# Will this change to a Trainium2 kernel pass its check?

The kernel runs 3 model parts in a row (starcoder3, gmlpb, pe) on the 8 cores of one Trainium2 chip. It is written with Tile and Bass and kept as a source tree under src/, which a build step joins into one file. The check builds it, runs it in the instruction-level simulator with the race detector on, and compares the outputs with a reference. The source before the change passes.

## The change

~~~diff
--- a/src/star/qkv.py
+++ b/src/star/qkv.py
@@ -5,6 +5,7 @@
 from src.common.plan import region
 from src.common.vectors import col
 from src.star.config import N, SCALE, T, PASSES
+HALVES = (1, 2)
 def place(s):
     g = s.g
     s.q, s.k, s.vT, s.v = (g.take(n, sh) for n, sh in (("q", [128, 3, T]), ("k", [128, T]), ("vT", [128, T]), ("v", [128, 5, 128])))
@@ -14,16 +15,16 @@
     s.x2s = region(s, "G", at).take("x2s", [80, 8, 384])
     c = region(s, "B", 18432)
     s.wkv_own = c.take("wkv_own", [128, 24, 64])
-    s.kv_own = [c.take(f"kv_own{p}", [128, n // 2]) for p, (_, n) in enumerate(PASSES)]
-    s.kv_all = [c.take(f"kv_all{p}", [128, 2, 2, n // 2]) for p, (_, n) in enumerate(PASSES)]
+    s.kv_own = [c.take(f"kv_own{p}", [64 * h, n // h]) for p, ((_, n), h) in enumerate(zip(PASSES, HALVES))]
+    s.kv_all = [c.take(f"kv_all{p}", [128, 2, h, n // h]) for p, ((_, n), h) in enumerate(zip(PASSES, HALVES))]
 def own_weights(s):
     s.dve.wait(*s.m["wkv"])
     for i, w in enumerate((s.wk, s.wv)):
         s.m["wkv_own"] = s.dve.mark(s.dve.e.tensor_copy(s.wkv_own[:, :, 32 * i : 32 * i + 32], w))
 def _kv(s, p, k, ps):
-    n = PASSES[p][1] // 2
+    n = PASSES[p][1] // HALVES[p]
     w = s.wkv_own[:, k]
-    for h in range(2):
+    for h in range(HALVES[p]):
         last = s.pe.e.matmul(ps[64 * h : 64 * h + 64, :n], lhsT=w, rhs=s.hT[p][:, k, h * n : (h + 1) * n], start=k == 0, stop=k == 23)
     return last
 def chunk(s, p, k, accs):
@@ -52,13 +53,13 @@
     s.m[("kv", p) if j is None else ("acc", p, j)] = pe.mark(last)
     yield i, ps
 def send_kv(s, p, i, ps, ring):
-    n = PASSES[p][1] // 2
+    n = PASSES[p][1] // HALVES[p]
     s.dve.wait(s.m["kv", p])
-    mark = s.dve.mark(s.dve.e.tensor_copy(s.kv_own[p], ps[:, :n]))
+    mark = s.dve.mark(s.dve.e.tensor_copy(s.kv_own[p], ps[: 64 * HALVES[p], :n]))
     ring.give(i, mark)
     def parts_of(rank):
         to = slice(32 * (rank % 4), 32 * (rank % 4) + 32)
-        return [(s.kv_all[p][to, v, h], s.kv_own[p][64 * h + 32 * v : 64 * h + 32 * v + 32, :]) for v in range(2) for h in range(2)]
+        return [(s.kv_all[p][to, v, h], s.kv_own[p][64 * h + 32 * v : 64 * h + 32 * v + 32, :]) for v in range(2) for h in range(HALVES[p])]
     s.m["kv_all", p] = s.exchange.to_group(f"kv{p}", parts_of, [mark])
     s.m["kv_read", p] = s.exchange.read
 def receive_kv(s, p):
~~~

## Review

The diff gives pass 0 one half and pass 1 two halves for kv_own and kv_all, in src/star/qkv.py. Which lines read kv_all after the exchange, and do they still assume two halves per pass?

~~~text
$ cat -n src/star/qkv.py | sed -n '1,80p'
1	from src.common import rope
2	from src.common.banks import half
3	from src.common.clock import Ring
4	from src.common.kit import F32, ALU, ACT
5	from src.common.plan import region
6	from src.common.vectors import col
7	from src.star.config import N, SCALE, T, PASSES
8	def place(s):
9	    g = s.g
10	    s.q, s.k, s.vT, s.v = (g.take(n, sh) for n, sh in (("q", [128, 3, T]), ("k", [128, T]), ("vT", [128, T]), ("v", [128, 5, 128])))
11	    at = g.at_ - g.first
12	    s.rope_s = Ring([g.take(f"rope_s{i}", [128, 384]) for i in range(4)])
13	    s.rope_a, s.rope_b = (Ring([g.take(f"rope_{n}{i}", [128, 384]) for i in range(2)]) for n in "ab")
14	    s.x2s = region(s, "G", at).take("x2s", [80, 8, 384])
15	    c = region(s, "B", 18432)
16	    s.wkv_own = c.take("wkv_own", [128, 24, 64])
17	    s.kv_own = [c.take(f"kv_own{p}", [128, n // 2]) for p, (_, n) in enumerate(PASSES)]
18	    s.kv_all = [c.take(f"kv_all{p}", [128, 2, 2, n // 2]) for p, (_, n) in enumerate(PASSES)]
19	def own_weights(s):
20	    s.dve.wait(*s.m["wkv"])
21	    for i, w in enumerate((s.wk, s.wv)):
22	        s.m["wkv_own"] = s.dve.mark(s.dve.e.tensor_copy(s.wkv_own[:, :, 32 * i : 32 * i + 32], w))
23	def _kv(s, p, k, ps):
24	    n = PASSES[p][1] // 2
25	    w = s.wkv_own[:, k]
26	    for h in range(2):
27	        last = s.pe.e.matmul(ps[64 * h : 64 * h + 64, :n], lhsT=w, rhs=s.hT[p][:, k, h * n : (h + 1) * n], start=k == 0, stop=k == 23)
28	    return last
29	def chunk(s, p, k, accs):
30	    pe = s.pe
31	    pe.wait(s.m["h", p][k], s.m["wkv_own"], s.m["wq"][k])
32	    n = PASSES[p][1]
33	    last = _kv(s, p, k, accs[3][1])
34	    if k == 23:
35	        s.m["kv", p] = pe.mark(last)
36	    for j in range(3):
37	        last = pe.e.matmul(accs[j][1][:, :n], lhsT=s.wq[:, k, j * 128 : (j + 1) * 128], rhs=s.hT[p][:, k], start=k == 0, stop=k == 23)
38	        if k == 23:
39	            s.m["acc", p, j] = pe.mark(last)
40	def block(s, p, j, ring):
41	    pe = s.pe
42	    n = PASSES[p][1]
43	    i, ps = ring.take(pe)
44	    for k in range(24):
45	        pe.wait(s.m["h", p][k])
46	        if j is None:
47	            last = _kv(s, p, k, ps)
48	        else:
49	            last = pe.e.matmul(ps[:, :n], lhsT=s.wq[:, k, j * 128 : (j + 1) * 128], rhs=s.hT[p][:, k], start=k == 0, stop=k == 23)
50	        if j is not None and k % 8 == 7 and k < 23:
51	            yield
52	    s.m[("kv", p) if j is None else ("acc", p, j)] = pe.mark(last)
53	    yield i, ps
54	def send_kv(s, p, i, ps, ring):
55	    n = PASSES[p][1] // 2
56	    s.dve.wait(s.m["kv", p])
57	    mark = s.dve.mark(s.dve.e.tensor_copy(s.kv_own[p], ps[:, :n]))
58	    ring.give(i, mark)
59	    def parts_of(rank):
60	        to = slice(32 * (rank % 4), 32 * (rank % 4) + 32)
61	        return [(s.kv_all[p][to, v, h], s.kv_own[p][64 * h + 32 * v : 64 * h + 32 * v + 32, :]) for v in range(2) for h in range(2)]
62	    s.m["kv_all", p] = s.exchange.to_group(f"kv{p}", parts_of, [mark])
63	    s.m["kv_read", p] = s.exchange.read
64	def receive_kv(s, p):
65	    act, (t0, n) = s.act, PASSES[p]
66	    act.wait(s.m["kv_all", p], s.m["vec"])
67	    whole = s.kv_all[p].rearrange("p v h t -> p v (h t)")
68	    slot, k = s.rope_s.take(act)
69	    mark = act.mark(act.e.activation(k[:, :n], whole[:, 0], ACT.Identity, bias=col(s, N + "b_k"), scale=1.0))
70	    s.m["raw_qk", p, None] = (slot, k, mark)
71	    s.m["vT", p] = act.mark(act.e.activation(s.vT[:, t0 : t0 + n], whole[:, 1], ACT.Identity, bias=col(s, N + "b_v"), scale=1.0))
72	def evacuate(s, p, j, i, ps, ring):
73	    n, act = PASSES[p][1], s.act
74	    act.wait(s.m["acc", p, j], s.m["vec"])
75	    slot, q = s.rope_s.take(act)
76	    mark = act.mark(act.e.activation(q[:, :n], ps[:, :n], ACT.Identity, bias=s.bq_scaled[:, j : j + 1], scale=SCALE))
77	    ring.give(i, mark)
78	    s.m["raw_qk", p, j] = (slot, q, mark)
79	def rotate(s, p, j, ring):
80	    slot, q, mark = s.m["raw_qk", p, j]
~~~

receive_kv at qkv.py 67 rearranges v h t generically, so a half count of one still yields a row of n. Open hazards: region B layout growth, PSUM bank limits for n of pass 0, exchange semaphore counts with two parts instead of four, readers of kv_own and kv_all elsewhere. Where do PASSES, kv_own, kv_all and kv_read occur?

~~~text
$ grep -rnE 'PASSES|kv_own|kv_all|kv_read|to_group|"kv"|send_kv|HALVES' src
src/common/exchange.py:38:    def to_group(self, name, parts_of, after=()):
src/star/config.py:6:PASSES = (A, B)
src/star/order.py:59:    qkv.send_kv(s, 0, *accs[3], B(3))
src/star/order.py:66:    qkv.send_kv(s, 1, *next(qkv.block(s, 1, None, accs)), accs)
src/star/order.py:130:    down.load(s, [s.m["h2", 4], *s.m["mixall_read"], *(s.m["acc", 1, j] for j in range(3)), s.m["vT", 1], s.m["kv_read", 1]])
src/star/qkv.py:7:from src.star.config import N, SCALE, T, PASSES
src/star/qkv.py:16:    s.wkv_own = c.take("wkv_own", [128, 24, 64])
src/star/qkv.py:17:    s.kv_own = [c.take(f"kv_own{p}", [128, n // 2]) for p, (_, n) in enumerate(PASSES)]
src/star/qkv.py:18:    s.kv_all = [c.take(f"kv_all{p}", [128, 2, 2, n // 2]) for p, (_, n) in enumerate(PASSES)]
src/star/qkv.py:22:        s.m["wkv_own"] = s.dve.mark(s.dve.e.tensor_copy(s.wkv_own[:, :, 32 * i : 32 * i + 32], w))
src/star/qkv.py:24:    n = PASSES[p][1] // 2
src/star/qkv.py:25:    w = s.wkv_own[:, k]
src/star/qkv.py:31:    pe.wait(s.m["h", p][k], s.m["wkv_own"], s.m["wq"][k])
src/star/qkv.py:32:    n = PASSES[p][1]
src/star/qkv.py:35:        s.m["kv", p] = pe.mark(last)
src/star/qkv.py:42:    n = PASSES[p][1]
src/star/qkv.py:52:    s.m[("kv", p) if j is None else ("acc", p, j)] = pe.mark(last)
src/star/qkv.py:54:def send_kv(s, p, i, ps, ring):
src/star/qkv.py:55:    n = PASSES[p][1] // 2
src/star/qkv.py:56:    s.dve.wait(s.m["kv", p])
src/star/qkv.py:57:    mark = s.dve.mark(s.dve.e.tensor_copy(s.kv_own[p], ps[:, :n]))
src/star/qkv.py:61:        return [(s.kv_all[p][to, v, h], s.kv_own[p][64 * h + 32 * v : 64 * h + 32 * v + 32, :]) for v in range(2) for h in range(2)]
src/star/qkv.py:62:    s.m["kv_all", p] = s.exchange.to_group(f"kv{p}", parts_of, [mark])
src/star/qkv.py:63:    s.m["kv_read", p] = s.exchange.read
src/star/qkv.py:65:    act, (t0, n) = s.act, PASSES[p]
src/star/qkv.py:66:    act.wait(s.m["kv_all", p], s.m["vec"])
src/star/qkv.py:67:    whole = s.kv_all[p].rearrange("p v h t -> p v (h t)")
src/star/qkv.py:73:    n, act = PASSES[p][1], s.act
src/star/qkv.py:81:    t0, n = PASSES[p]
~~~

The diff changes the shape of two tiles in region B from offset 18432 on, kv_own0 and kv_all0; kv_all0 keeps its bytes per partition, but the fewer and wider rows of kv_own0 may move what follows. Which tiles are placed in region B, and what other regions exist with offsets?

~~~text
$ grep -rnE 'region\(|def region|def take|at_\b' src
src/pe/plan.py:7:    f, a, c, b = region(s, "F"), region(s, "A"), region(s, "C", 6144), region(s, "B")
src/pe/plan.py:22:    s.ejunk = region(s, "F", 24 * 1024 + 1792).take("ejunk", [128, 128])
src/pe/plan.py:24:    s.elm = region(s, "E", 28672).take("elm", [48, D])
src/pe/plan.py:25:    s.ebo = region(s, "F", 24 * 1024 + 1536).take("ebo", [1, 128])
src/pe/plan.py:28:    g = region(s, "G", 2304, 4864)
src/pe/plan.py:31:    q = region(s, "G", s.xown_byte, s.xown_byte + 4096)
src/pe/plan.py:32:    r = region(s, "G", s.xown_byte + 8192, s.q_byte)
src/pe/plan.py:33:    s.ewide = [r.take("ewide0", [128, TILES, 128]), region(s, "A", 30592).take("ewide1", [128, TILES, 128])]
src/pe/plan.py:36:    s.etmp = Ring([region(s, "A", 3072 * i).take(f"etmp{i}", [128, 2, T], F32) for i in range(2)])
src/pe/plan.py:37:    s.espread = region(s, "A", 17408).take("espread", [128, 2, T], F32)
src/pe/plan.py:39:    s.ehilo, s.erows = q.take("ehilo", [128, TILES, 2, 2]), region(s, "A", 14336).take("erows", [2, 2, T])
src/schedule.py:29:    g = s.g = region(s, "G")
src/schedule.py:37:    early = s.early = region(s, "B", 28 * 1024)
src/schedule.py:43:    s.q_byte = g.at_ - g.first
src/common/clock.py:30:    def take(self, clock):
src/common/arena.py:23:        self.arena, self.first, self.last, self.at_ = arena, first, last, first
src/common/arena.py:24:    def take(self, name, shape, dtype=BF):
src/common/arena.py:28:        t = self.arena.at(name, self.at_, shape, dtype)
src/common/arena.py:29:        self.at_ += (n + 31) // 32 * 32
src/common/arena.py:30:        assert self.at_ <= self.last, (name, self.at_, self.last)
src/common/arena.py:33:        self.at_ = self.first
src/common/banks.py:11:    def take(self, clock):
src/common/plan.py:12:def region(s, span, first=0, last=None):
src/gmlp/plan.py:5:    f, c, a = region(s, "F"), region(s, "C", 6144), region(s, "A")
src/gmlp/plan.py:8:    d = region(s, "D")
src/gmlp/plan.py:10:    old = region(s, "G", s.xown_byte)
src/gmlp/plan.py:19:    s.rows_a, s.rows_c = d.take("rows_a", [128, 1024]), region(s, "D", 28672).take("rows_c", [128, 1024])
src/gmlp/plan.py:20:    s.y1 = region(s, "D", 27648).take("y1", [64, 512])
src/star/down.py:8:    s.wd = region(s, "B").take("wd", [128, 6, D])
src/star/down.py:9:    e = region(s, "E")
src/star/down.py:11:    s.bd80 = region(s, "E").take("bd80", [80, D])
src/star/down.py:12:    s.part = [region(s, "E", 10240).take("part0", [128, TILES, 512]), one, e.take("part2", [128, TILES, 1536])]
src/star/down.py:13:    s.got = [region(s, "G", s.xown_byte).take("got0", [128, TILES, 512])]
src/star/down.py:14:    d = region(s, "D")
src/star/down.py:16:    s.y0 = region(s, "C").take("y0", [80, D])
src/star/first.py:7:    f, b, d = region(s, "F"), region(s, "B"), region(s, "D")
src/star/first.py:12:    s.ln_junk = region(s, "D", 18432).take("ln_junk", [128, D])
src/star/norm2.py:9:    t = region(s, "G", 2304, 2304 + 2560)
src/star/norm2.py:15:    s.h2 = region(s, "D").take("h2", [128, TILES, 8, 3, 128])
src/star/up.py:6:    s.wu = region(s, "A").take("wu", [128, 24, 768])
(49 lines in all)
~~~

The first of the two greps shows kv_read joined to down.load at order.py 130 and to_group at exchange.py 38; the second shows several region B tenants. What counts does the exchange set for each part, and do they depend on len of parts?

~~~text
$ cat -n src/common/exchange.py | sed -n '1,80p'
1	from concourse.replica_groups import CoreAddress, get_dma_mask_from_physical, logical_to_physical_core_id
2	from src.common.clock import Count
3	ALL = [list(range(8))]
4	LANES = 6
5	ROOT_TOTAL = 96
6	class Exchange:
7	    def __init__(self, tc, pool):
8	        self.tc, self.pool, self.n = tc, pool, 0
9	        self.lanes = [Count(tc, f"sent{i}") for i in range(LANES)]
10	        self.last = [None] * LANES
11	    def _lane(self):
12	        i = self.n % LANES
13	        self.n += 1
14	        self.pool.wait(self.last[i])
15	        return i, self.lanes[i]
16	    def _send(self, name, out, in_, after, sizes, **form):
17	        arrived = Count(self.tc, "x_" + name)
18	        barrier = {} if self.n else dict(bir_kernel_barrier=ALL)
19	        i, lane = self._lane()
20	        self.pool.wait(*after)
21	        self.pool.e.remote_dma_broadcast_einops(out, in_, arrived.sem, lane.sem, sizes=sizes or None, **form, **barrier)
22	        self.last[i] = self.read = lane.expect(self.pool.e.remote_dma_broadcast_local_sem_inc)
23	        return arrived.expect(16)
24	    def signal(self, name, after=()):
25	        arrived = Count(self.tc, "x_" + name)
26	        i, lane = self._lane()
27	        self.pool.wait(*after)
28	        ins = self.pool.e.remote_sem_update_broadcast(arrived.sem, lane.sem).ins
29	        self.last[i] = lane.expect(ins.local_sem_inc())
30	        return arrived.expect(ins.remote_sem_inc())
31	    def gather(self, name, out, in_, pattern, after=(), **sizes):
32	        return self._send(name, out, in_, after, sizes, repeat=pattern)
33	    def scatter(self, name, out, in_, pattern, after=(), **sizes):
34	        return self._send(name, out, in_, after, sizes, rearrange=pattern)
35	    def to_root(self, name, parts_of, after=()):
36	        n = len(parts_of(0))
37	        return self._direct(name, lambda rank: [(0, out, in_) for out, in_ in parts_of(rank)], 16 * n, ROOT_TOTAL * n, after, True)
38	    def to_group(self, name, parts_of, after=()):
39	        near = lambda rank: [(4 * (rank // 4) + r, out, in_) for out, in_ in parts_of(rank) for r in range(4)]
40	        n = 16 * len(near(0))
41	        return self._direct(name, near, n, n, after, False)
42	    def _direct(self, name, sends_of, most, total, after, to_root):
43	        arrived = Count(self.tc, "x_" + name)
44	        i, lane = self._lane()
45	        local, arrivals = {}, [0] * 8
46	        for arm in self.pool.e.switch_core_id():
47	            for count, n in after:
48	                self.pool.e.wait_ge(count.sem, n)
49	            rank, base = arm.logical % 8, arm.logical - arm.logical % 8
50	            engines = 0
51	            for to, out, in_ in sends_of(rank):
52	                phys = logical_to_physical_core_id(base + to, arm.node_id_4)
53	                peer, mask = CoreAddress.from_physical(phys), get_dma_mask_from_physical(arm.pa.phys, phys)
54	                self.pool.e.remote_dma(out, in_, arrived.sem, lane.sem, peer.pnc, peer.rid, mask)
55	                engines += mask.bit_count()
56	                if rank not in local:
57	                    arrivals[to] += mask.bit_count()
58	            local[rank] = engines
59	            if engines < most:
60	                self.pool.e.nop().then_inc(lane.sem, most - engines)
61	            if to_root and rank:
62	                self.pool.e.nop().then_inc(arrived.sem, total)
63	        assert all(a == total or not a for a in arrivals), arrivals
64	        self.last[i] = self.read = lane.expect(most)
65	        return arrived.expect(total)
~~~

The change uses lengths from PASSES in config.py. What are A and B, and T, so that the sizes can be computed?

~~~text
$ cat -n src/star/config.py | sed -n '1,30p'
1	N = "starcoder3_"
2	T, D = 640, 3072
3	TILES = 5
4	SCALE = 0.088388348
5	A, B = (0, 384), (384, 256)
6	PASSES = (A, B)
7	CHUNKS = ((0, 2), (2, 3))
~~~

Region and rounding rules decide addresses. How does arena.py place a tile and what does its assertion guard?

~~~text
$ cat -n src/common/arena.py | sed -n '1,50p'
1	from src.common.kit import BF, F32, KB
2	SBUF_BYTES = 206 * KB
3	WIDTH = {BF: 2, F32: 4}
4	class Arena:
5	    def __init__(self, nc, stack):
6	        self.nc, self.placed, self.names = nc, [], set()
7	        self.start = (nc.sbuf_base + 31) // 32 * 32
8	        self.slab = stack.enter_context(nc.sbuf_tensor("slab", [128, SBUF_BYTES // 2], BF))
9	        assert nc.sbuf_base >= self.start + SBUF_BYTES
10	        self.banks = [stack.enter_context(nc.psum_tensor(f"bank{i}", [128, 512], F32)) for i in range(8)]
11	    def at(self, name, byte, shape, dtype=BF):
12	        n = WIDTH[dtype]
13	        for s in shape[1:]:
14	            n *= s
15	        assert byte % 32 == 0 and byte + n <= SBUF_BYTES, (name, byte, n)
16	        assert name not in self.names, name
17	        self.names.add(name)
18	        t = self.nc.alloc_sbuf_tensor_at(name, list(shape), dtype, offset=self.start + byte)
19	        self.placed.append(t)
20	        return t[tuple(slice(None) for _ in shape)]
21	class Region:
22	    def __init__(self, arena, first, last):
23	        self.arena, self.first, self.last, self.at_ = arena, first, last, first
24	    def take(self, name, shape, dtype=BF):
25	        n = WIDTH[dtype]
26	        for s in shape[1:]:
27	            n *= s
28	        t = self.arena.at(name, self.at_, shape, dtype)
29	        self.at_ += (n + 31) // 32 * 32
30	        assert self.at_ <= self.last, (name, self.at_, self.last)
31	        return t
32	    def reset(self):
33	        self.at_ = self.first
~~~

PSUM accumulators are taken from rings in order.py. Which accs receive k and v of pass 0, and in what order do the blocks run?

~~~text
$ cat -n src/star/order.py | sed -n '1,75p'
1	from src.common import consts, fold, rope, vectors
2	from src.common.clock import Count
3	from src.common.kit import ACT
4	from src.gmlp import plan as gplan
5	from src.pe import plan as eplan
6	from src.star import attend, down, first, norm2, out, qkv, up
7	from src.star.config import N
8	def front(s):
9	    B = s.banks.ring
10	    s.m["eps"] = s.dve.mark(s.dve.e.memset(s.eps, 1e-5))
11	    first.load_first(s)
12	    _small_loads(s)
13	    s.preload(ACT.Sqrt)
14	    vectors.load(s)
15	    consts.build(s)
16	    fold.build(s)
17	    s.turn_ring = B(5, 6, 7)
18	    first.stats(s, 0)
19	    first.sum_on_act(s, 2)
20	    first.normalise(s, 0)
21	    first.stats(s, 1)
22	    first.squares_on_act(s, 2)
23	    wide, A, D = B(4, 5, 6, 7, 0, 1, 2, 3), s.act, s.dve
24	    first.turn(s, 0, wide)
25	    first.load_rest(s)
26	    first.normalise(s, 1)
27	    first.turn(s, 1, wide)
28	    first.copy(s, 0, (D, D, D))
29	    first.stats_from_sums(s, 2)
30	    first.normalise(s, 2)
31	    first.turn(s, 2, wide)
32	    first.copy(s, 1, (A, A, A))
33	    first.copy(s, 2, (A, D, A))
34	    qkv.own_weights(s)
35	    first.widen_gain(s)
36	    first.gain(s, 0, s.act)
37	    accs = [B(j).take(s.pe) for j in range(4)]
38	    for k in range(24):
39	        qkv.chunk(s, 0, k, accs)
40	        if k == 0:
41	            first.stats(s, 3)
42	        if k == 4:
43	            first.normalise(s, 3)
44	            first.turn(s, 3, s.turn_ring)
45	            first.copy(s, 3, (A, A, A))
46	            first.stats(s, 4)
47	        if k == 12:
48	            first.normalise(s, 4)
49	            first.turn(s, 4, s.turn_ring)
50	            first.copy(s, 4, (A, A, A))
51	            vectors.turn(s, s.turn_ring)
52	            qkv.scale_bias(s)
53	        if k == 16:
54	            s.m["tables"] = rope.tables(s, s.raw_tables, s.m["tables_raw"], 5, 64, True, s.wide, s.turn_ring, (s.cos, s.sin))
55	    out.load(s)
56	    up.load(s)
57	    s.m["rows_gone"] = [(s.dve, s.dve.n), (s.pe, s.pe.n)]
58	    first.gain(s, 1, s.dve)
59	    qkv.send_kv(s, 0, *accs[3], B(3))
60	    s.preload(ACT.Exp)
61	    for j in range(3):
62	        qkv.evacuate(s, 0, j, *accs[j], B(j))
63	        qkv.rotate(s, 0, j, s.turn_ring)
64	    accs = B(0, 1)
65	    s.score_ring, s.flip_ring, s.mix_ring = B(2, 3, 4), B(5, 6), B(7)
66	    qkv.send_kv(s, 1, *next(qkv.block(s, 1, None, accs)), accs)
67	    for part in qkv.block(s, 1, 0, accs):
68	        pass
69	    qkv.evacuate(s, 1, 0, *part, accs)
70	    qkv.rotate(s, 1, 0, s.flip_ring)
71	    qkv.receive_kv(s, 0)
72	    qkv.rotate(s, 0, None, s.flip_ring)
73	    qkv.turn_v(s, (0, 1, 2), s.flip_ring)
74	    units = _units(s)
75	    for j in (1, 2):
~~~

Placement: wd in region B starts at byte 0 (down.py 8) and order.py 130 loads it with kv_read of pass 1. Does load split wd in pieces with separate waits, so that the shifted kv tiles fall in other pieces?

~~~text
$ cat -n src/star/down.py | sed -n '1,60p'
1	from src.common.fold import fold
2	from src.common.kit import ALU, rows
3	from src.common.plan import region
4	from src.star.config import N, CHUNKS, TILES, D
5	GROUPS = ((0, 1), (1, 2), (3, 3))
6	ROWS = ((0, 1), (1, 2), (3, 2), (5, 1))
7	def place(s):
8	    s.wd = region(s, "B").take("wd", [128, 6, D])
9	    e = region(s, "E")
10	    one = e.take("part1", [128, TILES, 1024])
11	    s.bd80 = region(s, "E").take("bd80", [80, D])
12	    s.part = [region(s, "E", 10240).take("part0", [128, TILES, 512]), one, e.take("part2", [128, TILES, 1536])]
13	    s.got = [region(s, "G", s.xown_byte).take("got0", [128, TILES, 512])]
14	    d = region(s, "D")
15	    s.got += [d.take(f"got{j}", [128, TILES, 512]) for j in range(1, 6)]
16	    s.y0 = region(s, "C").take("y0", [80, D])
17	    s.all0 = [s.nc.dram_tensor(f"all0_{r}", [640, 512 * n], s.y0.dtype) for r, (_, n) in enumerate(ROWS)]
18	def load(s, after):
19	    s.m["bd80"] = s.stream.load(s.bd80, s.ins[N + "b_down"].partition_broadcast(80), after)
20	    s.m["wd"] = s.stream.slices(s.wd, rows(s.ins[N + "w_down"]), 1)
21	def send_residual(s):
22	    s.m["x2s"] = s.exchange.scatter("x2", s.x2s, s.x2, "R (S p) i f -> S (i p) R f", [s.m["x2", t] for t in range(TILES)])
23	    s.m["residual_sent"] = s.exchange.read
24	def add_bias(s):
25	    x = s.x2s.rearrange("p R f -> p (R f)")
26	    s.dve.wait(s.m["x2s"], s.m["bd80"])
27	    s.m["x2b"] = s.dve.mark(s.dve.e.tensor_tensor(x, x, s.bd80, ALU.add))
28	def partial(s, j, t, ring, clock):
29	    pe = s.pe
30	    g = next(i for i, (f, n) in enumerate(GROUPS) if f <= j < f + n)
31	    at = 512 * (j - GROUPS[g][0])
32	    c = next(i for i, (f, n) in enumerate(CHUNKS) if f <= t < f + n)
33	    b, ps = ring.take(pe)
34	    pe.wait(s.m["hid", c])
35	    for k in range(6):
36	        pe.wait(s.m["wd"][k])
37	        last = pe.e.matmul(ps, lhsT=s.hid[:, k, t * 128 : (t + 1) * 128], rhs=s.wd[:, k, j * 512 : (j + 1) * 512], start=k == 0, stop=k == 5)
38	    done = pe.mark(last)
39	    over = (s.m["mixall_read"], s.m.get("x2b"), s.m["part_sent", 0] if g == 2 else None)
40	    clock.wait(done, *over)
41	    out = s.part[g][:, t, at : at + 512]
42	    mark = clock.mark(clock.e.copy(out, ps) if clock is s.act else clock.e.tensor_copy(out, ps))
43	    ring.give(b, mark)
44	    s.m.setdefault(("partial", g), {})[j, t] = mark
45	def send(s, j, t0=0, n=TILES, after=None):
46	    g, first = next((i, f) for i, (f, w) in enumerate(GROUPS) if f <= j < f + w)
47	    at = slice(512 * (j - first), 512 * (j - first) + 512)
48	    marks = [m for (jj, t), m in s.m["partial", g].items() if jj == j and t0 <= t < t0 + n]
49	    if (j, t0) == (0, 0):
50	        marks.append(s.exchange.signal("free", [s.m["residual_sent"], *s.m["h_read"]]))
51	    tiles = slice(t0, t0 + n)
52	    mark = s.exchange.scatter(f"dn{j}_{t0}", s.got[j][:, tiles], s.part[g][:, tiles, at], "R (S p) i f -> S (R p) i f", [*marks, after])
53	    s.m.setdefault(("got", j), []).append(mark)
54	    s.m.setdefault(("part_sent", g), []).append(s.exchange.read)
55	def own(s, j, tiles, ring, clock):
56	    js, first, rows = slice(j * 512, (j + 1) * 512), 16 * tiles[0], 16 * (tiles[-1] + 1)
57	    res = s.x2s.rearrange("p R f -> p (R f)")[:rows, js]
58	    b, ps, mark = fold(s, s.got[j], tiles, rows, s.m["got", j], ring, res, s.m["x2b"])
59	    clock.wait(mark)
60	    out, src = s.y0[first:rows, js], ps[first:]
~~~

The placement sums so far: kv tiles end at 18432+3072+768+256+1536+1024=25088, below early at 28672. What runs between send_kv of pass 1 and down.load at order.py 130?

~~~text
$ cat -n src/star/order.py | sed -n '75,150p'
75	    for j in (1, 2):
76	        for part in qkv.block(s, 1, j, accs):
77	            next(units)
78	        qkv.evacuate(s, 1, j, *part, accs)
79	        qkv.rotate(s, 1, j, s.flip_ring)
80	    qkv.receive_kv(s, 1)
81	    qkv.rotate(s, 1, None, s.flip_ring)
82	    qkv.turn_v(s, (3, 4), s.flip_ring)
83	    s.attention = units
84	def _small_loads(s):
85	    raw = Count(s.tc, "tables_raw")
86	    for t, n in ((s.ga, "g_a"), (s.ba, "b_a")):
87	        raw.add(s.act.e.dma_start(out=t, in_=s.ins[N + n].rearrange("(p k) -> p k", p=128)), 16)
88	    for t, n in zip(s.raw_tables, ("cos", "sin")):
89	        s.m["tables_raw"] = raw.add(s.act.e.dma_start(out=t, in_=s.ins[N + n].rearrange("(p t) w -> p t w", p=128)), 16)
90	def _units(s):
91	    for u in range(18):
92	        if u < 15:
93	            attend.scores(s, u, s.score_ring)
94	            attend.start(s, u, s.score_ring)
95	        if u >= 3 and u % 3 == 2:
96	            attend.product(s, (u - 5) // 3, s.mix_ring)
97	            attend.send(s, (u - 5) // 3)
98	        if 1 <= u < 16:
99	            attend.finish(s, u - 1)
100	        if 2 <= u < 17:
101	            attend.turn(s, u - 2, s.flip_ring)
102	        yield
103	def back(s):
104	    B = s.banks.ring
105	    wo = B(0, 1)
106	    for _ in range(5):
107	        next(s.attention)
108	    for t in range(5):
109	        for third, _ in enumerate(out.tile(s, t, wo)):
110	            next(s.attention, None)
111	            if t in (2, 3) and third == 0:
112	                norm2.turn(s, t - 2, s.flip_ring)
113	        norm2.send_stats(s, t)
114	        if t:
115	            norm2.normalise(s, t - 1)
116	    s.preload(ACT.Gelu_apprx_tanh)
117	    s.m["mixall_read"] = [(s.pe, s.pe.n)]
118	    attention_over = [(s.pe, s.pe.n), (s.dve, s.dve.n), (s.act, s.act.n), (s.pool, s.pool.n), *s.m["mix_read"]]
119	    ring = B(2, 3, 4)
120	    up.block(s, 0, 0, ring)
121	    norm2.turn(s, 2, s.flip_ring)
122	    norm2.normalise(s, 4)
123	    up.block(s, 0, 1, ring)
124	    norm2.turn(s, 3, s.flip_ring)
125	    up.block(s, 0, 2, ring)
126	    norm2.turn(s, 4, s.flip_ring)
127	    down.send_residual(s)
128	    for m in range(3, 6):
129	        up.block(s, 0, m, ring)
130	    down.load(s, [s.m["h2", 4], *s.m["mixall_read"], *(s.m["acc", 1, j] for j in range(3)), s.m["vT", 1], s.m["kv_read", 1]])
131	    gplan.load_first(s, attention_over)
132	    down.add_bias(s)
133	    s.down_ring = B(5, 6, 7, 0)
134	    for m in range(6):
135	        up.block(s, 1, m, ring)
136	        if m == 4:
137	            for t in range(2):
138	                down.partial(s, 0, t, s.down_ring, (s.dve, s.act)[t % 2])
139	            down.send(s, 0, 0, 2)
140	    up_over = [(s.pe, s.pe.n), (s.act, s.act.n)]
141	    for t in (2, 3):
142	        down.partial(s, 0, t, s.down_ring, (s.dve, s.act)[t % 2])
143	    down.send(s, 0, 2, 2)
144	    gplan.load_second(s, up_over, s.m["got", 0])
145	    eplan.load_early(s, up_over)
146	    s.bulk = iter([(0, 4)] + [(j, t) for j in range(1, 6) for t in range(5)])
147	    fill(s, 1)
148	    down.send(s, 0, 4, 1)
149	    fill(s, 2)
150	    down.own(s, 0, range(4), s.down_ring, s.act)
~~~

Exchanges share six lanes by order of call in exchange.py 11 to 15. Which exchange calls exist in src?

~~~text
$ grep -rnE 'exchange\.(signal|gather|scatter|to_root|to_group|read|last)' src
src/pe/mlp.py:40:        s.m["egot", j] = s.exchange.scatter(f"edn{j}", s.egot[:, :, j * 512 : (j + 1) * 512], s.epart[:, :, j * 512 : (j + 1) * 512], "R (S p) i f -> S (R p) i f", marks)
src/pe/mlp.py:52:        s.m["all2", j] = s.exchange.to_root(f"y2_{j}", lambda rank: [(out[rank], s.y2[:, js])], [mark])
src/pe/attend.py:36:    s.m["emixall"] = s.exchange.gather("emix", s.emixall, s.emix, "R p t -> S p R t", [s.m["emix", h] for h in (0, 1)])
src/pe/out.py:25:    s.m["est"] = s.exchange.gather("est", s.egot_st, s.est, "R p i t -> S p R i t", [s.m["ex2", t] for t in range(TILES)])
src/pe/out.py:27:    s.m["ex2s"] = s.exchange.scatter("ex2", s.ex2s, s.ex2, "R (S p) i f -> S (i p) R f", [s.m["ex2", t] for t in range(TILES)])
src/pe/out.py:39:    s.m["eh2"] = s.exchange.gather("eh", s.eh2, s.ehown, "R p t -> S p R t", [mark])
src/schedule.py:51:    s.pool.wait(*s.exchange.last)
src/gmlp/gate.py:30:    s.m["gate"] = s.exchange.scatter(f"gate{b}", s.gate, s.mixed, "R (S p) i f -> S (i p) R f", marks)
src/gmlp/gate.py:31:    s.m["mixed_free"] = [s.exchange.read]
src/gmlp/gate.py:64:        s.m["all1", first] = s.exchange.gather(f"y1_{first}", out, in_, "R (i p) f -> S (R p) i f", [ready], p=16)
src/gmlp/enter.py:58:    s.m["sv"] = s.exchange.scatter(f"sv{b}", s.sv, v, "R (i p) (S f) -> S (R p) i f", [done], p=16)
src/gmlp/enter.py:59:    s.m["v_sent"] = s.exchange.read
src/star/down.py:22:    s.m["x2s"] = s.exchange.scatter("x2", s.x2s, s.x2, "R (S p) i f -> S (i p) R f", [s.m["x2", t] for t in range(TILES)])
src/star/down.py:23:    s.m["residual_sent"] = s.exchange.read
src/star/down.py:50:        marks.append(s.exchange.signal("free", [s.m["residual_sent"], *s.m["h_read"]]))
src/star/down.py:52:    mark = s.exchange.scatter(f"dn{j}_{t0}", s.got[j][:, tiles], s.part[g][:, tiles, at], "R (S p) i f -> S (R p) i f", [*marks, after])
src/star/down.py:54:    s.m.setdefault(("part_sent", g), []).append(s.exchange.read)
src/star/down.py:69:    s.m["all0", r] = s.exchange.to_root(f"y0_{r}", lambda rank: [(out[rank], s.y0[:, f * 512 : (f + w) * 512])], ready)
src/star/norm2.py:17:    s.m["stats", t] = s.exchange.gather(f"st{t}", s.norm_got[t], s.norm_st[:, t], "R p t -> S p R t", [s.m["x2", t]])
src/star/norm2.py:37:    s.m["h2", t] = s.exchange.gather(f"h{t}", s.h2[:, t], s.hown[t], "R p h t -> S p R h t", [mark])
src/star/norm2.py:38:    s.m["h_read"] = [*s.m.get("h_read", []), s.exchange.read]
src/star/attend.py:61:    s.m["mixall", t] = s.exchange.gather(f"mix{t}", s.mixall[t], s.mix[t], "R p h t -> S p R h t", [s.m["mix", t]])
src/star/attend.py:62:    s.m["mix_read"].append(s.exchange.read)
src/star/qkv.py:62:    s.m["kv_all", p] = s.exchange.to_group(f"kv{p}", parts_of, [mark])
src/star/qkv.py:63:    s.m["kv_read", p] = s.exchange.read
~~~

The lane rotation over six lanes also shows the pool waiting kv lanes before later sends. Bank 3 now keeps upper partitions unwritten by kv of pass 0: do the scores of attend.py start afresh there before any read?

~~~text
$ cat -n src/star/attend.py | sed -n '1,65p'
1	from src.common import softmax
2	from src.common.clock import Ring
3	from src.common.plan import region
4	from src.star.config import TILES
5	UNITS = [(t, h) for t in range(TILES) for h in range(3)]
6	def place(s):
7	    f = region(s, "F")
8	    s.soft = softmax.rings(f, "sm", 512)
9	    s.pT = Ring([f.take(f"pT{i}", [128, 4, 3, 128]) for i in range(2)])
10	    s.mix = [f.take(f"mix{t}", [128, 3, 128]) for t in range(TILES)]
11	    e = region(s, "E")
12	    s.mixall = [e.take(f"mixall{t}", [128, 8, 3, 128]) for t in range(TILES)]
13	    s.m["mix_read"] = []
14	def span(t):
15	    first = 0 if t < 4 else 1
16	    return first, t + 1 - first
17	def scores(s, u, ring):
18	    t, h = UNITS[u]
19	    r0, nb = span(t)
20	    n, pe = nb * 128, s.pe
21	    b, ps = ring.take(pe)
22	    need = [s.m["qk", p, j] for p in range(1 if t < 3 else 2) for j in (None, h)]
23	    pe.wait(*need, s.m["diag"], s.m["edge"], s.m["ident"])
24	    pe.e.matmul(ps[:, :n], lhsT=s.q[:, h, t * 128 : (t + 1) * 128], rhs=s.k[:, r0 * 128 : r0 * 128 + n], start=True, stop=False)
25	    if t >= 3:
26	        pe.e.matmul(ps[:, :128], lhsT=s.c["ident"], rhs=s.c["edge"], start=False, stop=False)
27	    last = pe.e.matmul(ps[:, n - 128 : n], lhsT=s.c["ident"], rhs=s.c["diag"], start=False, stop=True)
28	    s.m["s", u] = (b, ps, n, pe.mark(last))
29	def start(s, u, ring):
30	    b, ps, n, mark = s.m["s", u]
31	    if u == 0:
32	        for e in (s.dve, s.act):
33	            e.wait(s.m["rows_gone"])
34	    s.m["started", u] = softmax.start(s, b, ps, n, mark, ring, s.soft)
35	def finish(s, u):
36	    s.m["p", u] = softmax.finish(s, s.m["started", u], s.soft)
37	def turn(s, u, ring):
38	    t, h = UNITS[u]
39	    clock = s.act
40	    if h == 0:
41	        s.pT_now, s.m["pT"] = s.pT.open(), []
42	    i, pT, credit = s.pT_now
43	    clock.wait(*credit)
44	    nb = span(t)[1]
45	    s.m["pT"].append(softmax.turn(s, *s.m["p", u], nb, pT[:, :nb, h], ring, clock, s.soft))
46	def product(s, t, ring):
47	    r0, nb = span(t)
48	    pe = s.pe
49	    slot, pT, _ = s.pT_now
50	    b, ps = ring.take(pe)
51	    pe.wait(*s.m["pT"], *(s.m["v", r0 + k] for k in range(nb)))
52	    for k in range(nb):
53	        last = pe.e.matmul(ps[:, :384], lhsT=s.v[:, r0 + k], rhs=pT[:, k], start=k == 0, stop=k == nb - 1)
54	    done = pe.mark(last)
55	    s.pT.give(slot, done)
56	    s.dve.wait(done)
57	    mark = s.dve.mark(s.dve.e.tensor_copy(s.mix[t], ps[:, :384].rearrange("p (h t) -> p h t", h=3)))
58	    ring.give(b, mark)
59	    s.m["mix", t] = mark
60	def send(s, t):
61	    s.m["mixall", t] = s.exchange.gather(f"mix{t}", s.mixall[t], s.mix[t], "R p h t -> S p R h t", [s.m["mix", t]])
62	    s.m["mix_read"].append(s.exchange.read)
~~~

The wd load in down.py 20 goes through stream.slices, whose waits were not yet seen. Does Stream.load make the SP queue wait for every mark passed, before the wd slices that follow without marks?

~~~text
$ cat -n src/common/stream.py | sed -n '1,30p'
1	from src.common.clock import Count
2	RING = 10
3	class Stream:
4	    def __init__(self, tc, sp):
5	        self.sp, self.n = sp, 0
6	        self.lanes = [Count(tc, f"lane{i}") for i in range(RING)]
7	        self.last = [None] * RING
8	    def load(self, out, in_, after=()):
9	        lane = self.n % RING
10	        self.sp.wait(self.last[lane], *after)
11	        mark = self.lanes[lane].add(self.sp.e.dma_start(out=out, in_=in_), 16)
12	        self.last[lane] = mark
13	        self.n += 1
14	        return mark
15	    def slices(self, out, in_, step, after=()):
16	        marks, total = [], out.shape[1]
17	        for k in range(0, total, step):
18	            n = min(step, total - k)
19	            marks += [self.load(out[:, k : k + n], in_[:, k : k + n], after)] * n
20	        return marks
~~~

stream.py 10 puts every mark of the after list on SP before the copies. The part-size limit was not printed and stays open, with low weight. Does the changed kernel pass?

## Verdict

1. The change gives pass 0 (n=384, config.py 5) one half: 64 output partitions in bank 3, kv_own0 [64,384], kv_all0 [128,2,1,384]. Pass 1 keeps two halves.
2. Memory: from 18432, 3072+768+256+1536+1024 ends at 25088. early starts at 28672 (schedule.py 37). No overlap with it.
3. wd covers these bytes (down.py 8). Its load waits for vT 1, acc 1 and kv_read 1 (order.py 130; stream.py 10 puts them on SP). Reads of kv_own0 are covered by lane 0: Pool waits for it at the seventh exchange (exchange.py 11-15), before the send behind h2 4.
4. Counts: to_group derives n from len(near(0)), so 16*2*4=128 replaces 256, for the wait and the sends alike (exchange.py 39-65).
5. PSUM: 384 F32 columns fit the 512 of a bank (arena.py 10). DVE copies only the written 64 rows. Scores on bank 3 start with start=True over [:, :n] (attend.py 24), after the DVE mark given at qkv.py 58.
6. Values: rows 0-31 are k, 32-63 v; receive_kv flattens (h t) generically to 384 tokens (qkv.py 67-71).
7. Open: a size limit on one remote_dma part was not seen; likely none at 768 bytes a row. That risk weighs most, and likely comes out well.

Forecast: passes.

## The check

~~~text
tile_stack_starcoder3_gmlpb_pe.py: 39 modules, 1762 lines
Relative error of output 0 in the simulator: 5.228e-03
Relative error of output 1 in the simulator: 7.738e-03
Relative error of output 2 in the simulator: 8.427e-03
1 passed
~~~

## What the pass rests on

The check passed, so the part size of a send held too. The choice for a break is the mark passed to to_group for pass 0, which orders the copy into kv_own0 before the sends. What stands ahead of the kv0 send on Pool in src?

~~~text
$ grep -rnE 's\.pool|pool\.e\.|gpsimd|pool =' src
src/pe/enter.py:8:    s.pool.wait(s.m["all1", 0], s.m["block1_over"])
src/pe/enter.py:9:    s.m["exown"] = s.pool.mark(s.pool.e.tensor_copy(s.exown, from_))
src/schedule.py:17:        s.pid = {n: e.partition_id() for n, e in (("pool", tc.nc.gpsimd), ("dve", tc.nc.vector))}
src/schedule.py:51:    s.pool.wait(*s.exchange.last)
src/schedule.py:52:    s.pool.mark(s.pool.e.nop())
src/schedule.py:60:    for e in (s.pe, s.act, s.dve, s.pool):
src/common/state.py:14:        self.pool = Clock(tc, nc.gpsimd, "pool")
src/common/consts.py:4:    pool = s.pool
src/common/consts.py:5:    mark = pool.mark(pool.e.memset(t, value))
src/common/consts.py:8:        mark = pool.mark(pool.e.affine_select(out=t, in_=t, compare_op=op, fill=fill_, base=base, pattern=pattern, channel_multiplier=mult))
src/common/consts.py:21:    pool, t = s.pool, s.c["rot_pair"]
src/common/consts.py:23:    mark = pool.mark(pool.e.memset(t, 0.0))
src/common/consts.py:26:        mark = pool.mark(pool.e.affine_select(out=two[:, :, e], in_=two[:, :, e], compare_op=ALU.not_equal, fill=sign, base=-1 if e == 0 else 0, pattern=[[-2, 64]], channel_multiplier=1))
src/common/fold.py:4:    pool, comb = s.pool, s.comb
src/common/fold.py:5:    mark = pool.mark(pool.e.memset(comb, 0.0))
src/common/fold.py:9:        mark = pool.mark(pool.e.affine_select(out=t, in_=t, compare_op=ALU.not_equal, fill=1.0, base=-16 * r, pattern=[[-1, 16]], channel_multiplier=1))
src/common/exchange.py:21:        self.pool.e.remote_dma_broadcast_einops(out, in_, arrived.sem, lane.sem, sizes=sizes or None, **form, **barrier)
src/common/exchange.py:22:        self.last[i] = self.read = lane.expect(self.pool.e.remote_dma_broadcast_local_sem_inc)
src/common/exchange.py:28:        ins = self.pool.e.remote_sem_update_broadcast(arrived.sem, lane.sem).ins
src/common/exchange.py:46:        for arm in self.pool.e.switch_core_id():
src/common/exchange.py:48:                self.pool.e.wait_ge(count.sem, n)
src/common/exchange.py:54:                self.pool.e.remote_dma(out, in_, arrived.sem, lane.sem, peer.pnc, peer.rid, mask)
src/common/exchange.py:60:                self.pool.e.nop().then_inc(lane.sem, most - engines)
src/common/exchange.py:62:                self.pool.e.nop().then_inc(arrived.sem, total)
src/star/first.py:93:        e = helper if k % 4 == 3 else s.pool
src/star/order.py:118:    attention_over = [(s.pe, s.pe.n), (s.dve, s.dve.n), (s.act, s.act.n), (s.pool, s.pool.n), *s.m["mix_read"]]
~~~

The edit must match whole lines of the changed qkv.py. How do the lines of send_kv read now, and do they occur once?

~~~text
$ cat -n src/star/qkv.py | sed -n '55,66p'
55	def send_kv(s, p, i, ps, ring):
56	    n = PASSES[p][1] // HALVES[p]
57	    s.dve.wait(s.m["kv", p])
58	    mark = s.dve.mark(s.dve.e.tensor_copy(s.kv_own[p], ps[: 64 * HALVES[p], :n]))
59	    ring.give(i, mark)
60	    def parts_of(rank):
61	        to = slice(32 * (rank % 4), 32 * (rank % 4) + 32)
62	        return [(s.kv_all[p][to, v, h], s.kv_own[p][64 * h + 32 * v : 64 * h + 32 * v + 32, :]) for v in range(2) for h in range(HALVES[p])]
63	    s.m["kv_all", p] = s.exchange.to_group(f"kv{p}", parts_of, [mark])
64	    s.m["kv_read", p] = s.exchange.read
65	def receive_kv(s, p):
66	    act, (t0, n) = s.act, PASSES[p]
~~~

first.py 93 puts three of four steps of gain on Pool, and order.py 58 calls gain for pass 1 just before send_kv of pass 0. Which marks hold Pool there, and could they order the send after the DVE copy anyway?

~~~text
$ cat -n src/star/first.py | sed -n '77,100p'
77	def copy(s, t, clocks):
78	    p, c = (0, t) if t < 3 else (1, t - 3)
79	    for piece, (ring, b, ps, done) in enumerate(s.m["turned", t]):
80	        clock = clocks[piece]
81	        clock.wait(done, s.m["ln_sums"] if p else None)
82	        out = s.hT[p][:, piece * 8 : piece * 8 + 8, c * 128 : (c + 1) * 128]
83	        src = half(ps).rearrange("p (k t) -> p k t", k=8)
84	        s.m["raw", p, piece, c] = clock.mark(clock.e.copy(out, src) if clock is s.act else clock.e.tensor_copy(out, src))
85	        ring.give(b, s.m["raw", p, piece, c])
86	def widen_gain(s):
87	    s.dve.wait(s.m["tables_raw"])
88	    for i, t in enumerate((s.ga, s.ba)):
89	        s.m["gab"] = s.dve.mark(s.dve.e.tensor_copy(s.gab[:, i], t))
90	def gain(s, p, helper):
91	    s.m["h", p] = []
92	    for k in range(24):
93	        e = helper if k % 4 == 3 else s.pool
94	        e.wait(s.m["gab"], *(s.m["raw", p, k // 8, c] for c in range((3, 2)[p])))
95	        h, g, b = s.hT[p][:, k], s.gab[:, 0, k : k + 1], s.gab[:, 1, k : k + 1]
96	        ins = e.e.activation(h, h, ACT.Identity, bias=b, scale=g) if e is s.act else e.e.tensor_scalar(h, h, g, b, ALU.mult, ALU.add)
97	        s.m["h", p].append(e.mark(ins))
~~~

first.py 94 makes Pool wait for gab and raw marks, none of them from the copy at qkv.py 58, so the mark in line 63 is what orders the pass 0 sends behind that copy. With that one mark taken away for pass 0, which message does the check give?

The mark of the DVE copy, passed as after to to_group (qkv.py 63), becomes the wait_ge on Pool at exchange.py 48. It guards the new kv_own0 of 64 rows by 384 columns: the sends of pass 0 may start only once the copy has filled it. Without it, Pool goes on straight from the gain steps of pass 1, which wait for raw marks and not for the kv matmuls. The sends should then read kv_own0 before DVE has written it, or with no order to that write.

~~~diff
--- a/src/star/qkv.py
+++ b/src/star/qkv.py
@@ -60,7 +60,7 @@
     def parts_of(rank):
         to = slice(32 * (rank % 4), 32 * (rank % 4) + 32)
         return [(s.kv_all[p][to, v, h], s.kv_own[p][64 * h + 32 * v : 64 * h + 32 * v + 32, :]) for v in range(2) for h in range(HALVES[p])]
-    s.m["kv_all", p] = s.exchange.to_group(f"kv{p}", parts_of, [mark])
+    s.m["kv_all", p] = s.exchange.to_group(f"kv{p}", parts_of, [mark] if p else [])
     s.m["kv_read", p] = s.exchange.read
 def receive_kv(s, p):
     act, (t0, n) = s.act, PASSES[p]
~~~

The run fails on kv_own0 at the sends of pass 0: likely an uninitialized read, since Pool likely gets there before the DVE copy; otherwise a RaceCondition between the DVE write and the remote DMA read.

~~~text
tile_stack_starcoder3_gmlpb_pe.py: 39 modules, 1762 lines
E   concourse.bass_interp.WorkerFailure: Worker process crashed during simulation: 1 (exit code 1), 2 (exit code 1), 3 (exit code 1), 4 (exit code 1), 5 (exit code 1), 6 (exit code 1), 7 (exit code 1), 8 (exit code 1)
E   Worker 1 raised RuntimeError: Attempt to read data for sbuf tensor timed_kernel/kv_own0_168 (id: 77) accessed memory that's uninitialized [len(self.mem_ids) = 209]
E   caused by RuntimeError: in instruction I-936: OpDebugInfo(OpDebugInfoData { op_name: None, tensorizer_id: None, filename: Some("tile_stack_starcoder3_gmlpb_pe.py"), lineno: Some(178), bass_funcname: Some("common_exchange__Exchange._direct"), kernel_name: Some("test_tile_stack_starcoder3_gmlpb_pe:timed_kernel"), 
E   (The other workers' errors are in this exception's `raised`, and on stderr.)
1 failed
~~~

## Why

In src/star/qkv.py the change gives pass 0 one half: kv_own0 becomes 64 rows of 384 columns, and kv_all0 keeps 384 columns per row of k or v. The qkv tiles from byte 18432 of region B end at 25088, below early at 28672. In src/common/exchange.py, to_group takes its count from the parts, so the kv0 count falls from 256 to 128 for sending and waiting alike. The passing run bears out the whole but isolates neither placement nor count. The broken run isolates one order: without the DVE copy's mark for pass 0, worker 1 reports an uninitialized read of kv_own0 in _direct, as forecast. In these runs, the kv0 sends held when Pool waited for the mark of the copy into kv_own0, and failed when that wait was gone.

Read before the verdict: src/star/qkv.py:1-80, src/common/exchange.py:1-80, src/star/config.py:1-30, src/common/arena.py:1-50, src/star/order.py:1-75, src/star/down.py:1-60, src/star/order.py:75-150, src/star/attend.py:1-65, src/common/stream.py:1-30.
